# Will this change to a Trainium2 kernel pass its check?

The kernel runs 3 model parts in a row (starcoder3, gmlpb, pe) on the 8 cores of one Trainium2 chip. It is written with Tile and Bass and kept as a source tree under src/, which a build step joins into one file. The check builds it, runs it in the instruction-level simulator with the race detector on, and compares the outputs with a reference. The source before the change passes.

## The change

~~~diff
--- a/src/gmlp/enter.py
+++ b/src/gmlp/enter.py
@@ -44,7 +44,7 @@
             pe.wait(s.m["ghT"], s.m["win", b, side])
             for k in range(4):
                 for h in (0, 1):
-                    last = pe.e.matmul(ps[64 * h : 64 * h + 64, :256], lhsT=s.ghT[:, k], rhs=s.win[b][:, k, c + 256 * h : c + 256 * h + 256], start=False, stop=k == 3)
+                    last = pe.e.matmul(ps[64 * h : 64 * h + 64, :256], lhsT=s.ghT[:, k], rhs=s.win[b][:, c // 256 + h, k], start=False, stop=k == 3)
             act.wait(pe.mark(last), *s.m.get("uv_free", []))
             for h in (0, 1):
                 g = act.mark(act.e.activation(s.uv[to, 512 * j + 256 * h : 512 * j + 256 * h + 256], ps[64 * h : 64 * h + 64, :256], ACT.Gelu_apprx_tanh))
--- a/src/gmlp/gate.py
+++ b/src/gmlp/gate.py
@@ -58,7 +58,7 @@
     for k in range(12):
         pe.wait(thirds[k // 4])
         for h in (0, 1):
-            last = pe.e.matmul(ps[64 * h : 64 * h + 64, :256], lhsT=s.gpT[:, k], rhs=s.wout[b][:, k, 256 * h : 256 * h + 256], start=False, stop=k == 11)
+            last = pe.e.matmul(ps[64 * h : 64 * h + 64, :256], lhsT=s.gpT[:, k], rhs=s.wout[b][:, h, k], start=False, stop=k == 11)
     done = pe.mark(last)
     dve.wait(done)
     act.wait(done)
--- a/src/gmlp/order.py
+++ b/src/gmlp/order.py
@@ -7,39 +7,37 @@
     x, ready = s.y0[:64, :512], list(s.m["y0", 0])
     for b in (0, 1):
         enter.norm_in(s, b, x, ready)
-        if b == 0:
-            down.send(s, 0, 4, 1)
         fill(s, 11)
         enter.turn(s, b, ring)
         enter.seed(s, b, big)
         fill(s, 2)
         enter.project(s, b, big)
         if b == 0:
-            plan.load_win1(s, 1, (0, 1), [s.m["sv"], (s.pe, s.pe.n)])
-            down.own(s, 0, range(4, 5), s.down_ring, s.act)
+            plan.load_win(s, 1, 1, (0, 1), [s.m["sv"], (s.pe, s.pe.n)])
         else:
             down.settle(s)
-            down.send(s, 1, after=s.m["sv"])
-        fill(s, 8)
+            down.send(s, 0, 4, 1, after=s.m["sv"])
+            eplan.load(s, ("w_k", "w_q"), [s.m["sv"], s.m["wu_over"]])
+        fill(s, 7)
         pos.turn(s, b, ring)
-        fill(s, 8)
+        fill(s, 2)
         gate.mix(s, b, big)
         if b == 0:
-            plan.load_win1(s, 1, (2, 3), [s.m["gate"]])
-            plan.load_win1(s, 0, range(4), ())
+            plan.load_win(s, 1, 1, (2, 3), [s.m["gate"]])
+            plan.load_win(s, 1, 0, range(4), ())
             plan.load_rest1(s)
-            down.send_rows(s, 0, [s.m["gate"]])
+            eplan.load_bias(s)
         else:
-            down.send(s, 2, after=s.m["gate"])
+            down.own(s, 0, range(4, 5), s.down_ring, s.act)
         gate.seed(s, b, big, x, ready)
-        fill(s, 15)
+        fill(s, 12 - 2 * b)
         out = (s.gX, s.y1)[b]
         ready = gate.leave(s, b, s.banks.ring(1, 2, 3), out)
         x = out
-    eplan.load(s, ("w_up",), [s.m["gate"]])
+    eplan.load(s, ("w_v", "w_o"), [s.m["gate"]])
     gate.send(s, ready)
     down.settle(s)
-    eplan.load(s, ("w_down",), [s.m["all1", 0]])
+    eplan.load(s, ("w_up", "w_down"), [s.m["all1", 0]])
     eplan.load_scale(s, s.els, "ls_a", None)
     eplan.load_scale(s, s.elm, "ls_m", None)
     s.m["block1_over"] = [(s.pe, s.pe.n), (s.dve, s.dve.n), (s.act, s.act.n)]
--- a/src/gmlp/plan.py
+++ b/src/gmlp/plan.py
@@ -2,10 +2,13 @@
 from src.common.plan import region
 from src.gmlp.config import N
 def place(s):
-    s.win = [region(s, "F").take(f"win{b}", [128, 4, 3072]) for b in (0, 1)]
-    s.wout = [region(s, "C", 6144).take("wout0", [128, 12, 512]), region(s, "E", 15360).take("wout1", [128, 12, 512])]
+    s.win = [region(s, "F").take(f"win{b}", [128, 12, 4, 256]) for b in (0, 1)]
+    s.wout = [x.take(f"wout{b}", [128, 2, 12, 256]) for b, x in enumerate((region(s, "C", 6144), region(s, "E", 15360)))]
     d = region(s, "D")
     s.wpos_raw = d.take("wpos_raw", [128, 4, 512])
+    s.gs = [d.take(f"gs{b}", [128, 192]) for b in (0, 1)]
+    s.bs = [d.take(f"bs{b}", [128, 192]) for b in (0, 1)]
+    s.rows_a = d.take("rows_a", [128, 1024])
     old = region(s, "G", s.xown_byte)
     s.posT = [old.take(f"posT{b}", [128, 4, 512]) for b in (0, 1)]
     s.gX = d.take("gX", [64, 512])
@@ -13,34 +16,34 @@
     s.uv = d.take("uv", [128, 1536])
     s.sv, s.mixed = d.take("sv", [128, 4, 192]), d.take("mixed", [128, 4, 192])
     s.gate, s.gpT = d.take("gate", [64, 8, 192]), d.take("gpT", [128, 12, 64])
-    s.gs = [d.take(f"gs{b}", [128, 192]) for b in (0, 1)]
-    s.bs = [d.take(f"bs{b}", [128, 192]) for b in (0, 1)]
-    s.rows_a, s.rows_c = d.take("rows_a", [128, 1024]), region(s, "D", 28672).take("rows_c", [128, 1024])
-    s.y1 = region(s, "D", 27648).take("y1", [64, 512])
     s.gsm = d.take("gsm", [128, 48], F32)
+    d.at_ = max(d.at_, d.first + 20 * 1024)
+    s.rows_c, s.y1 = d.take("rows_c", [128, 1024]), d.take("y1", [64, 512])
+    assert d.at_ <= d.first + 24 * 1024
     s.bin_rows, s.bout_rows = [s.rows_a, s.rows_c], [s.rows_a[96:97, :512], s.rows_a[96:97, 512:]]
 def load_first(s, after):
     st, ins = s.stream, s.ins
-    s.m["win", 0, 0] = s.m["win", 0, 1] = st.slices(s.win[0], rows(ins[N + "w_in0"]), 1, after)
-    s.m["wout", 0] = st.slices(s.wout[0], rows(ins[N + "w_out0"]), 6)
+    s.sp.wait(*after)
+    for side in (1, 0):
+        load_win(s, 0, side, range(4), ())
+    for b in (0, 1):
+        s.m["wout", b] = [st.load(s.wout[b][:, h], rows(ins[N + f"w_out{b}"])[:, :, 256 * h : 256 * h + 256]) for h in (0, 1)]
 def _rows(s, out, b):
     return [s.stream.load(out[32 * i : 32 * i + 1, :], b[i * 1024 : (i + 1) * 1024].unsqueeze(0)) for i in range(3)]
-def load_second(s, up_over, quiet):
+def load_second(s, after):
     st, ins = s.stream, s.ins
-    s.sp.wait(*up_over)
+    s.sp.wait(*after)
     s.m["bin", 0] = _rows(s, s.rows_a, ins[N + "b_in0"])
-    s.sp.wait(*quiet)
     s.m["wpos", 0] = st.load(s.wpos_raw, rows(ins[N + "w_pos0"]))
     s.m["bout"] = [st.load(s.bout_rows[b], ins[N + f"b_out{b}"].unsqueeze(0)) for b in (0, 1)]
     s.m["gsbs"] = []
     for b in (0, 1):
         s.m["gsbs"] += [st.load(s.gs[b], ins[N + f"g_s{b}"].partition_broadcast(128)), st.load(s.bs[b], ins[N + f"b_s{b}"].partition_broadcast(128))]
-    s.m["wout", 1] = st.slices(s.wout[1], rows(ins[N + "w_out1"]), 6)
-def load_win1(s, side, ks, after):
+def load_win(s, b, side, ks, after):
     s.sp.wait(*after)
-    w, c = rows(s.ins[N + "w_in1"]), slice(1536 * side, 1536 * side + 1536)
+    w = rows(s.ins[N + f"w_in{b}"]).rearrange("p k (c f) -> p k c f", f=256)
     for k in ks:
-        s.m.setdefault(("win", 1, side), []).append(s.stream.load(s.win[1][:, k : k + 1, c], w[:, k : k + 1, c]))
+        s.m.setdefault(("win", b, side), []).append(s.stream.load(s.win[b][:, 6 * side : 6 * side + 6, k], w[:, k, 6 * side : 6 * side + 6]))
 def load_rest1(s):
     s.m["bin", 1] = _rows(s, s.rows_c, s.ins[N + "b_in1"])
     s.m["wpos", 1] = s.stream.load(s.wpos_raw, rows(s.ins[N + "w_pos1"]), s.m["pos_turned", 0])
--- a/src/gmlp/pos.py
+++ b/src/gmlp/pos.py
@@ -10,7 +10,7 @@
             last = pe.e.transpose(half(ps)[:, r * 128 : (r + 1) * 128], s.wpos_raw[:, p, r * 128 : (r + 1) * 128], s.c["ident"])
         done = pe.mark(last)
         reads.append(done)
-        clock.wait(done, s.m["residual_sent"], s.m["h_read"], s.m["folded", 0])
+        clock.wait(done, s.m["residual_sent"], s.m["h_read"], s.m["folded", 0, 0] if b else None)
         out, src = s.posT[b][:, :, p * 128 : (p + 1) * 128], half(ps)[:, :512].rearrange("p (r q) -> p r q", r=4)
         mark = clock.mark(clock.e.copy(out, src) if clock is s.act else clock.e.tensor_copy(out, src))
         ring.give(i, mark)
--- a/src/pe/mlp.py
+++ b/src/pe/mlp.py
@@ -7,7 +7,7 @@
         b, ps = ring.take(pe)
         pe.wait(s.m["e", "w_up"], s.m["eh2"])
         for k in range(8):
-            last = pe.e.matmul(ps[:, :T], lhsT=s.ew["w_up"][:, k, m * 128 : (m + 1) * 128], rhs=s.eh2[:, k], start=k == 0, stop=k == 7)
+            last = pe.e.matmul(ps[:, :T], lhsT=s.ew["w_up"][:, m, k], rhs=s.eh2[:, k], start=k == 0, stop=k == 7)
         blocks.append((b, ps[:, :T], pe.mark(last)))
     rstd, shift = s.espread[:, 0], s.espread[:, 1]
     dve.wait(*s.m["spread"], s.m["egw"])
@@ -29,7 +29,7 @@
             b, ps = ring.take(pe)
             pe.wait(s.m["e", "w_down"], s.m["ehid"])
             for k in range(4):
-                last = pe.e.matmul(ps, lhsT=s.ehid[:, k, t * 128 : (t + 1) * 128], rhs=s.ew["w_down"][:, k, j * 512 : (j + 1) * 512], start=k == 0, stop=k == 3)
+                last = pe.e.matmul(ps, lhsT=s.ehid[:, k, t * 128 : (t + 1) * 128], rhs=s.ew["w_down"][:, 2 * j : 2 * j + 2, k], start=k == 0, stop=k == 3)
             done = pe.mark(last)
             clock = s.dve if t % 2 else s.act
             clock.wait(done, *s.m["block1_over"])
--- a/src/pe/order.py
+++ b/src/pe/order.py
@@ -5,26 +5,26 @@
 from src.star.order import fill
 def run(s):
     B = s.banks.ring
-    own = lambda j, ring=s.down_ring, clock=s.act: down.own(s, j, range(5), ring, clock)
+    own = lambda j, ring: down.own(s, j, range(5), ring, s.act)
     consts.build_late(s)
     s.preload(ACT.Exp)
     qkv.tables(s, B(1, 2))
     fill(s, 31)
-    own(1)
     enter.own_columns(s, s.pid["pool"])
     plan.store_y1(s)
-    down.send(s, 3, after=s.m["all1", 0])
+    down.settle(s)
+    down.send(s, 1, after=s.m["all1", 0])
+    down.send_rows(s, 0)
+    down.send(s, 2)
     enter.normalise(s, [B(i) for i in (1, 2, 3, 4)])
-    down.send(s, 4)
     fill(s, 5)
     big, small = B(1, 2), B(3, 4)
-    sr, tr, mr = B(0, 7), B(3, 4), B(1)
+    sr, tr, mr = B(0, 2), B(3, 4), B(1)
     k, q = qkv.block(s, "w_k", big), qkv.block(s, "w_q", big)
     qkv.evacuate(s, "w_k", k, big, small)
     v = qkv.block(s, "w_v", big)
     qkv.evacuate(s, "w_q", q, big, small)
     qkv.evacuate(s, "w_v", v, big, small)
-    s.down_ring = B(5, 6, 2)
     for u in range(9):
         if u < 6:
             attend.scores(s, u, sr)
@@ -34,31 +34,40 @@
             attend.finish(s, u - 1)
         if u == 1:
             qkv.turn_v(s, small)
+        if u == 6:
+            down.settle(s)
+            down.send(s, 3)
         if u in (5, 8):
             attend.product(s, (u - 5) // 3, mr)
         if 2 <= u < 8:
             attend.turn(s, u - 2, tr)
     attend.send(s)
     s.preload(ACT.Gelu_apprx_tanh)
-    fill(s, 99)
-    down.settle(s)
-    own_ring, out_ring = B(0, 5), B(1, 2)
+    own_ring, out_ring = B(0, 1), B(2, 3)
+    own(1, own_ring)
     own(2, own_ring)
-    down.send_rows(s, 1, [s.m["emixall"]])
-    down.send(s, 5)
-    own(3, own_ring)
+    fill(s, 4)
     out.weight_sums(s, B(4))
     for t in range(3):
         out.tile(s, t, out_ring)
     out.send_stats(s)
-    out.send_x2(s, B(3))
-    own(4, own_ring)
-    out.statistics(s, [B(6), B(7)])
-    down.send_rows(s, 2, [s.m["eh2"]])
+    out.send_x2(s, B(4))
+    fill(s, 19)
+    out.statistics(s, [B(3), B(4)])
+    fill(s, 6)
+    down.settle(s)
+    down.send_rows(s, 1, [s.m["eh2"]])
+    down.send(s, 4)
+    own(3, own_ring)
+    fill(s, 99)
+    down.settle(s)
+    down.send(s, 5)
     mlp.up(s, B(1, 2, 3, 4))
     out.send_residual(s)
+    own(4, own_ring)
+    down.send_rows(s, 2)
+    mlp.down(s, B(4, 5, 6, 7))
     own(5, own_ring)
     down.send_rows(s, 3)
-    mlp.down(s, B(4, 5, 6, 7))
     mlp.own(s, B(1, 2))
 
--- a/src/pe/out.py
+++ b/src/pe/out.py
@@ -10,7 +10,7 @@
     pe.e.matmul(o, lhsT=s.c["ones"][0:1, :], rhs=s.ebo, start=True, stop=False)
     pe.wait(s.m["emixall"])
     for k in range(8):
-        last = pe.e.matmul(o, lhsT=s.emixall[:, k, t * 128 : (t + 1) * 128], rhs=s.ew["w_o"][:, k], start=False, stop=k == 7)
+        last = pe.e.matmul(o, lhsT=s.emixall[:, k, t * 128 : (t + 1) * 128], rhs=s.ew["w_o"][:, 0, k], start=False, stop=k == 7)
     done = pe.mark(last)
     slot, d = s.ehn.take(dve)
     dve.wait(done, s.m["els_a"], s.m["exown"])
@@ -45,7 +45,7 @@
     pe.wait(ready, s.m["e", "w_up"])
     for m in range(4):
         for k in range(8):
-            last = pe.e.matmul(ps[:, 2 * m : 2 * m + 2], lhsT=s.ew["w_up"][:, k, m * 128 : (m + 1) * 128], rhs=s.egb[:, k], start=k == 0, stop=k == 7)
+            last = pe.e.matmul(ps[:, 2 * m : 2 * m + 2], lhsT=s.ew["w_up"][:, m, k], rhs=s.egb[:, k], start=k == 0, stop=k == 7)
     done = pe.mark(last)
     dve.wait(done)
     dve.wait(dve.mark(dve.e.tensor_copy(s.egw, ps[:, :8].rearrange("p (m v) -> p m v", m=4))))
--- a/src/pe/plan.py
+++ b/src/pe/plan.py
@@ -5,7 +5,7 @@
 from src.pe.config import N, T, D, TILES
 def place(s):
     f, a, c, d = region(s, "F"), region(s, "A"), region(s, "C", 6144), region(s, "D")
-    s.ew = {n: a.take("e" + n, [128, k, m]) for n, k, m in (("w_k", 8, 128), ("w_q", 8, 128), ("w_v", 8, 128), ("w_o", 8, 128), ("w_up", 8, 512), ("w_down", 4, D))}
+    s.ew = {n: a.take("e" + n, sh) for n, sh in (("w_k", [128, 1, 8, 128]), ("w_q", [128, 1, 8, 128]), ("w_v", [128, 1, 8, 128]), ("w_o", [128, 1, 8, 128]), ("w_up", [128, 4, 8, 128]), ("w_down", [128, 4, 4, 256]))}
     s.all1 = c.take("all1", [128, 4, 512])
     s.emixall = c.take("emixall", [128, 8, T])
     s.els = c.take("els", [128, 128])
@@ -31,7 +31,7 @@
     s.elm = region(s, "E", 28672).take("elm", [48, D])
     s.ebo = region(s, "F", 24 * 1024 + 1536).take("ebo", [1, 128])
     s.all2 = [s.nc.dram_tensor(f"all2_{h}", [T, 512], s.y2.dtype) for h in range(2)]
-    s.out1 = s.nc.dram_tensor("out1", [512, 512], s.y2.dtype)
+    s.out1 = s.nc.dram_tensor("out1", [2, 512, 256], s.y2.dtype)
     g = region(s, "G", 2304, 4864)
     s.ecos, s.esin = g.take("ecos", [128, T]), g.take("esin", [128, T])
     s.eraw = [g.take(f"eraw{i}", [128, TILES, 32]) for i in range(2)]
@@ -47,13 +47,18 @@
     st, ins = s.stream, s.ins
     s.m["etab"] = [st.load(r, ins[N + n].rearrange("(p t) w -> p t w", p=128), after) for n, r in zip(("cos", "sin"), s.eraw)]
     s.m["ebo"] = st.load(s.ebo, ins[N + "b_o"].unsqueeze(0))
-    s.m["ebd"] = st.load(s.rows_c[96:97, :], ins[N + "b_down"].unsqueeze(0))
+def load_bias(s):
+    s.m["ebd"] = s.stream.load(s.rows_c[96:97, :], s.ins[N + "b_down"].unsqueeze(0))
 def load(s, names, after):
     s.sp.wait(*after)
     for n in names:
-        s.m["e", n] = s.stream.slices(s.ew[n], rows(s.ins[N + n]), 8)
+        w, src = s.ew[n], rows(s.ins[N + n])
+        f = w.shape[3]
+        s.m["e", n] = [s.stream.load(w[:, c], src[:, :, f * c : f * c + f]) for c in range(w.shape[1])]
 def load_scale(s, out, name, after):
     s.m["e" + name] = s.stream.load(out, s.ins[N + name].partition_broadcast(out.shape[0]), [after])
 def store_y1(s):
-    s.m["out1"] = s.stream.load(s.out1[:, :].rearrange("(i p) f -> p i f", p=128), s.all1, [s.m["all1", 0], s.m["all1", 3]])
+    ready = [s.m["all1", 0], s.m["all1", 3]]
+    for c in range(2):
+        s.m["out1"] = s.stream.load(s.out1[c].rearrange("(i p) f -> p i f", p=128), s.all1[:, :, 256 * c : 256 * c + 256], ready)
 
--- a/src/pe/qkv.py
+++ b/src/pe/qkv.py
@@ -11,7 +11,7 @@
     pe.wait(s.m["e", name])
     for k in (0, 4, 2, 6, 1, 5, 3, 7):
         pe.wait(s.m["ehT"][k])
-        last = pe.e.matmul(ps[:, :T], lhsT=s.ew[name][:, k], rhs=s.ehT[:, k], start=k == 0, stop=k == 7)
+        last = pe.e.matmul(ps[:, :T], lhsT=s.ew[name][:, 0, k], rhs=s.ehT[:, k], start=k == 0, stop=k == 7)
     return i, ps, pe.mark(last)
 def evacuate(s, name, acc, ring, rot_ring):
     i, ps, ready = acc
--- a/src/schedule.py
+++ b/src/schedule.py
@@ -50,9 +50,8 @@
 def finish(s, done):
     s.pool.wait(*s.exchange.last)
     s.pool.mark(s.pool.e.nop())
-    shown = {"out1": s.out1[:, :]}
-    for name, tensors in (("all0", s.all0), ("all2", s.all2)):
-        shown |= {(name, i): t[:, :] for i, t in enumerate(tensors)}
+    shown = {"out1": s.out1[:, :, :]}
+    shown |= {("all0", i): t[:, :, :] for i, t in enumerate(s.all0)} | {("all2", i): t[:, :] for i, t in enumerate(s.all2)}
     for key, t in shown.items():
         count, n = s.m[key]
         done[count.sem, n] = [t]
@@ -61,10 +60,12 @@
         done[e.sem, e.n] = []
     done[s.act.sem, s.act.n] = rest + [b[:] for b in s.arena.banks]
 def store(nc, s, outs):
+    by_columns = lambda t: t.rearrange("c t f -> t c f")
     for r, (f, n) in enumerate(down.ROWS):
-        nc.sync.dma_start(out=outs[0][:, f * 512 : (f + n) * 512], in_=s.all0[r][:, :])
+        out = outs[0][:, f * 512 : (f + n) * 512]
+        nc.sync.dma_start(out=out.rearrange("t (c f) -> t c f", f=256), in_=by_columns(s.all0[r][:, :, :]))
         if r == 0:
-            nc.sync.dma_start(out=outs[1], in_=s.out1[:, :])
+            nc.sync.dma_start(out=outs[1].rearrange("t (c f) -> t c f", f=256), in_=by_columns(s.out1[:, :, :]))
     for h in range(2):
         nc.sync.dma_start(out=outs[2][:, 512 * h : 512 * h + 512], in_=s.all2[h][:, :])
 
--- a/src/star/config.py
+++ b/src/star/config.py
@@ -4,5 +4,5 @@
 SCALE = 0.088388348
 A, B = (0, 384), (384, 256)
 PASSES = (A, B)
-CHUNKS = ((0, 2), (2, 3))
+CHUNKS = ((0, 2), (2, 2), (4, 1))
 
--- a/src/star/down.py
+++ b/src/star/down.py
@@ -6,18 +6,21 @@
 ROWS = ((0, 1), (1, 2), (3, 2), (5, 1))
 def place(s):
     b = region(s, "B")
-    s.wd = [b.take(f"wd{j}", [128, 6, 512]) for j in range(6)]
+    s.wd = [b.take(f"wd{j}", [128, 2, 6, 256]) for j in range(6)]
     s.bd80 = region(s, "E").take("bd80", [80, D])
     s.part = [region(s, "E", 5120 * (j % SLOTS)).take(f"part{j}", [128, TILES, 512]) for j in range(6)]
-    s.got = [region(s, "G", s.xown_byte).take("got0", [128, TILES, 512])]
+    s.got = [region(s, "G", s.xown_byte + 4096).take("got0", [128, TILES, 512])]
     s.got += [region(s, "B", 6144 * (j - 1)).take(f"got{j}", [128, TILES, 512]) for j in range(1, 5)]
     s.got += [region(s, "D", 14336).take("got5", [128, TILES, 512])]
     s.y0 = region(s, "C").take("y0", [80, D])
-    s.all0 = [s.nc.dram_tensor(f"all0_{r}", [640, 512 * n], s.y0.dtype) for r, (_, n) in enumerate(ROWS)]
-def load(s, after):
+    s.all0 = [s.nc.dram_tensor(f"all0_{r}", [2 * n, 640, 256], s.y0.dtype) for r, (_, n) in enumerate(ROWS)]
+def load(s, blocks, after):
+    s.sp.wait(*after)
+    for j in blocks:
+        c = 512 * j
+        s.m["wd", j] = [s.stream.load(s.wd[j][:, h], rows(s.ins[N + "w_down"])[:, :, c + 256 * h : c + 256 * h + 256]) for h in range(2)]
+def load_bias(s, after):
     s.m["bd80"] = s.stream.load(s.bd80, s.ins[N + "b_down"].partition_broadcast(80), after)
-    w = rows(s.ins[N + "w_down"])
-    s.m["wd"] = [s.stream.load(s.wd[j], w[:, :, 512 * j : 512 * j + 512]) for j in range(6)]
 def send_residual(s):
     s.m["x2s"] = s.exchange.scatter("x2", s.x2s, s.x2, "R (S p) i f -> S (i p) R f", [s.m["x2", t] for t in range(TILES)])
     s.m["residual_sent"] = s.exchange.read
@@ -29,11 +32,11 @@
     pe = s.pe
     c = next(i for i, (f, n) in enumerate(CHUNKS) if f <= t < f + n)
     b, ps = ring.take(pe)
-    pe.wait(s.m["hid", c], s.m["wd"][j])
+    pe.wait(s.m["hid", c], s.m["wd", j])
     for k in range(6):
         if k:
             yield
-        last = pe.e.matmul(ps, lhsT=s.hid[:, k, t * 128 : (t + 1) * 128], rhs=s.wd[j][:, k], start=k == 0, stop=k == 5)
+        last = pe.e.matmul(ps, lhsT=s.hid[:, k, t * 128 : (t + 1) * 128], rhs=s.wd[j][:, :, k], start=k == 0, stop=k == 5)
     done = pe.mark(last)
     def empty():
         over = (s.m["mixall_read"], s.m.get("x2b"), s.m["part_sent", j - SLOTS] if j >= SLOTS else None)
@@ -64,11 +67,11 @@
     out, src = s.y0[first:rows, js], ps[first:]
     done = clock.mark(clock.e.copy(out, src) if clock is s.act else clock.e.tensor_copy(out, src))
     ring.give(b, done)
-    s.m["folded", j] = mark
+    s.m["folded", j, tiles[0]] = mark
     s.m["y0", j] = [*s.m.get(("y0", j), []), done]
 def send_rows(s, r, after=()):
     f, w = ROWS[r]
-    out = s.all0[r][:, :].rearrange("(i s p) f -> s i p f", s=8, p=16)
+    out = s.all0[r][:, :, :].rearrange("c (i s p) f -> s i p c f", s=8, p=16)
     ready = [*(m for j in range(f, f + w) for m in s.m["y0", j]), *after]
     s.m["all0", r] = s.exchange.to_root(f"y0_{r}", lambda rank: [(out[rank], s.y0[:, f * 512 : (f + w) * 512])], ready)
 
--- a/src/star/order.py
+++ b/src/star/order.py
@@ -107,6 +107,8 @@
     wo = B(0, 1)
     for _ in range(5):
         next(s.attention)
+    kv_over = [*(s.m["acc", 1, j] for j in range(3)), s.m["vT", 1], s.m["kv_read", 1], s.m["rows_gone"]]
+    s.sp.wait(*kv_over)
     for t in range(5):
         for third, _ in enumerate(out.tile(s, t, wo)):
             next(s.attention, None)
@@ -115,45 +117,50 @@
         norm2.send_stats(s, t)
         if t:
             norm2.normalise(s, t - 1)
+        if t < 4:
+            down.load(s, [t], [s.m["mixall", t]])
     s.preload(ACT.Gelu_apprx_tanh)
     s.m["mixall_read"] = [(s.pe, s.pe.n)]
     attention_over = [(s.pe, s.pe.n), (s.dve, s.dve.n), (s.act, s.act.n), (s.pool, s.pool.n), *s.m["mix_read"]]
+    down.load_bias(s, s.m["mixall_read"])
+    down.load(s, [4], ())
     ring = B(2, 3, 4)
-    up.block(s, 0, 0, ring)
-    norm2.turn(s, 2, s.flip_ring)
-    norm2.normalise(s, 4)
-    up.block(s, 0, 1, ring)
-    norm2.turn(s, 3, s.flip_ring)
-    up.block(s, 0, 2, ring)
-    norm2.turn(s, 4, s.flip_ring)
-    down.send_residual(s)
-    for m in range(3, 6):
-        up.block(s, 0, m, ring)
-    down.load(s, [s.m["h2", 4], *s.m["mixall_read"], *(s.m["acc", 1, j] for j in range(3)), s.m["vT", 1], s.m["kv_read", 1]])
-    gplan.load_first(s, attention_over)
-    down.add_bias(s)
     s.down_ring = B(5, 6, 7, 0)
     for m in range(6):
-        up.block(s, 1, m, ring)
-        if m == 4:
-            for t in range(2):
-                _partial(s, t)
+        _whole(s, up.block(s, 0, m, ring))
+        if m < 3:
+            norm2.turn(s, 2 + m, s.flip_ring)
+        if m == 0:
+            norm2.normalise(s, 4)
+        if m == 2:
+            down.send_residual(s)
+    up0_over = [(s.pe, s.pe.n)]
+    down.load(s, [5], [s.m["h2", 4]])
+    gplan.load_first(s, attention_over)
+    gplan.load_second(s, up0_over)
+    eplan.load_early(s, [(s.act, s.act.n)])
+    down.add_bias(s)
+    for m in range(6):
+        _whole(s, up.block(s, 1, m, ring))
+        if m == 1:
+            for t in (0, 1):
+                _whole(s, down.partial(s, 0, t, s.down_ring, (s.dve, s.act)[t]))
             down.send(s, 0, 0, 2)
-    up_over = [(s.pe, s.pe.n), (s.act, s.act.n)]
     for t in (2, 3):
-        _partial(s, t)
+        _whole(s, down.partial(s, 0, t, s.down_ring, (s.dve, s.act)[t - 2]))
     down.send(s, 0, 2, 2)
-    gplan.load_second(s, up_over, s.m["got", 0])
-    eplan.load_early(s, up_over)
-    eplan.load(s, ("w_k", "w_q", "w_v", "w_o"), ())
     s.bulk = _bulk(s)
-    fill(s, 11)
+    fill(s, 13)
     down.own(s, 0, range(4), s.down_ring, s.act)
-def _partial(s, t):
-    for _ in down.partial(s, 0, t, s.down_ring, (s.dve, s.act)[t % 2]):
+def _whole(s, steps):
+    for _ in steps:
         pass
     down.settle(s)
 def _bulk(s):
+    for m in range(6):
+        down.settle(s)
+        yield from up.block(s, 2, m, s.down_ring)
+    s.m["wu_over"] = (s.pe, s.pe.n)
     for j, t in [(0, 4)] + [(j, t) for j in range(1, 6) for t in range(5)]:
         down.settle(s)
         yield from down.partial(s, j, t, s.down_ring, s.act)
--- a/src/star/up.py
+++ b/src/star/up.py
@@ -15,10 +15,15 @@
     b, ps = ring.take(pe)
     pe.wait(*(s.m["h2", t] for t in range(f, f + n)))
     for k in range(24):
+        if k and k % 4 == 0:
+            yield
         pe.wait(s.m["wu"][k])
         last = pe.e.matmul(ps[:, :w], lhsT=s.wu[:, k, m * 128 : (m + 1) * 128], rhs=s.h2[:, f : f + n, k // 3, k % 3], start=k == 0, stop=k == 23)
     done = pe.mark(last)
-    act.wait(done)
-    s.m["hid", c] = act.mark(act.e.activation(s.hid[:, m, t0 : t0 + w], ps[:, :w], ACT.Gelu_apprx_tanh, bias=col(s, N + "b_up", m), scale=1.0))
-    ring.give(b, s.m["hid", c])
+    def empty():
+        act.wait(done)
+        s.m["hid", c] = act.mark(act.e.activation(s.hid[:, m, t0 : t0 + w], ps[:, :w], ACT.Gelu_apprx_tanh, bias=col(s, N + "b_up", m), scale=1.0))
+        ring.give(b, s.m["hid", c])
+    s.unsettled = empty
+    yield
 
~~~

## Review

The change reshapes weight tiles in regions A, B, C, E and F, moves tiles in regions D and G, reorders loads and sends, and splits the up projection into three chunks. What does src/star/order.py run, in which order, and where do the attention, bulk and load steps stand before the change?

~~~text
$ cat -n src/star/order.py | sed -n '85,164p'
85	    s.attention = units
86	def _small_loads(s):
87	    raw = Count(s.tc, "tables_raw")
88	    for t, n in ((s.ga, "g_a"), (s.ba, "b_a")):
89	        raw.add(s.act.e.dma_start(out=t, in_=s.ins[N + n].rearrange("(p k) -> p k", p=128)), 16)
90	    for t, n in zip(s.raw_tables, ("cos", "sin")):
91	        s.m["tables_raw"] = raw.add(s.act.e.dma_start(out=t, in_=s.ins[N + n].rearrange("(p t) w -> p t w", p=128)), 16)
92	def _units(s):
93	    for u in range(18):
94	        if u < 15:
95	            attend.scores(s, u, s.score_ring)
96	            attend.start(s, u, s.score_ring)
97	        if u >= 3 and u % 3 == 2:
98	            attend.product(s, (u - 5) // 3, s.mix_ring)
99	            attend.send(s, (u - 5) // 3)
100	        if 1 <= u < 16:
101	            attend.finish(s, u - 1)
102	        if 2 <= u < 17:
103	            attend.turn(s, u - 2, s.flip_ring)
104	        yield
105	def back(s):
106	    B = s.banks.ring
107	    wo = B(0, 1)
108	    for _ in range(5):
109	        next(s.attention)
110	    for t in range(5):
111	        for third, _ in enumerate(out.tile(s, t, wo)):
112	            next(s.attention, None)
113	            if t in (2, 3) and third == 0:
114	                norm2.turn(s, t - 2, s.flip_ring)
115	        norm2.send_stats(s, t)
116	        if t:
117	            norm2.normalise(s, t - 1)
118	    s.preload(ACT.Gelu_apprx_tanh)
119	    s.m["mixall_read"] = [(s.pe, s.pe.n)]
120	    attention_over = [(s.pe, s.pe.n), (s.dve, s.dve.n), (s.act, s.act.n), (s.pool, s.pool.n), *s.m["mix_read"]]
121	    ring = B(2, 3, 4)
122	    up.block(s, 0, 0, ring)
123	    norm2.turn(s, 2, s.flip_ring)
124	    norm2.normalise(s, 4)
125	    up.block(s, 0, 1, ring)
126	    norm2.turn(s, 3, s.flip_ring)
127	    up.block(s, 0, 2, ring)
128	    norm2.turn(s, 4, s.flip_ring)
129	    down.send_residual(s)
130	    for m in range(3, 6):
131	        up.block(s, 0, m, ring)
132	    down.load(s, [s.m["h2", 4], *s.m["mixall_read"], *(s.m["acc", 1, j] for j in range(3)), s.m["vT", 1], s.m["kv_read", 1]])
133	    gplan.load_first(s, attention_over)
134	    down.add_bias(s)
135	    s.down_ring = B(5, 6, 7, 0)
136	    for m in range(6):
137	        up.block(s, 1, m, ring)
138	        if m == 4:
139	            for t in range(2):
140	                _partial(s, t)
141	            down.send(s, 0, 0, 2)
142	    up_over = [(s.pe, s.pe.n), (s.act, s.act.n)]
143	    for t in (2, 3):
144	        _partial(s, t)
145	    down.send(s, 0, 2, 2)
146	    gplan.load_second(s, up_over, s.m["got", 0])
147	    eplan.load_early(s, up_over)
148	    eplan.load(s, ("w_k", "w_q", "w_v", "w_o"), ())
149	    s.bulk = _bulk(s)
150	    fill(s, 11)
151	    down.own(s, 0, range(4), s.down_ring, s.act)
152	def _partial(s, t):
153	    for _ in down.partial(s, 0, t, s.down_ring, (s.dve, s.act)[t % 2]):
154	        pass
155	    down.settle(s)
156	def _bulk(s):
157	    for j, t in [(0, 4)] + [(j, t) for j in range(1, 6) for t in range(5)]:
158	        down.settle(s)
159	        yield from down.partial(s, j, t, s.down_ring, s.act)
160	def fill(s, n):
161	    down.settle(s)
162	    for _ in range(n):
163	        next(s.bulk, None)
~~~

How do partial, send, own and settle in src/star/down.py use tiles, banks and marks before the change?

~~~text
$ cat -n src/star/down.py | sed -n '1,80p'
1	from src.common.fold import fold
2	from src.common.kit import ALU, rows
3	from src.common.plan import region
4	from src.star.config import N, CHUNKS, TILES, D
5	SLOTS = 3
6	ROWS = ((0, 1), (1, 2), (3, 2), (5, 1))
7	def place(s):
8	    b = region(s, "B")
9	    s.wd = [b.take(f"wd{j}", [128, 6, 512]) for j in range(6)]
10	    s.bd80 = region(s, "E").take("bd80", [80, D])
11	    s.part = [region(s, "E", 5120 * (j % SLOTS)).take(f"part{j}", [128, TILES, 512]) for j in range(6)]
12	    s.got = [region(s, "G", s.xown_byte).take("got0", [128, TILES, 512])]
13	    s.got += [region(s, "B", 6144 * (j - 1)).take(f"got{j}", [128, TILES, 512]) for j in range(1, 5)]
14	    s.got += [region(s, "D", 14336).take("got5", [128, TILES, 512])]
15	    s.y0 = region(s, "C").take("y0", [80, D])
16	    s.all0 = [s.nc.dram_tensor(f"all0_{r}", [640, 512 * n], s.y0.dtype) for r, (_, n) in enumerate(ROWS)]
17	def load(s, after):
18	    s.m["bd80"] = s.stream.load(s.bd80, s.ins[N + "b_down"].partition_broadcast(80), after)
19	    w = rows(s.ins[N + "w_down"])
20	    s.m["wd"] = [s.stream.load(s.wd[j], w[:, :, 512 * j : 512 * j + 512]) for j in range(6)]
21	def send_residual(s):
22	    s.m["x2s"] = s.exchange.scatter("x2", s.x2s, s.x2, "R (S p) i f -> S (i p) R f", [s.m["x2", t] for t in range(TILES)])
23	    s.m["residual_sent"] = s.exchange.read
24	def add_bias(s):
25	    x = s.x2s.rearrange("p R f -> p (R f)")
26	    s.dve.wait(s.m["x2s"], s.m["bd80"])
27	    s.m["x2b"] = s.dve.mark(s.dve.e.tensor_tensor(x, x, s.bd80, ALU.add))
28	def partial(s, j, t, ring, clock):
29	    pe = s.pe
30	    c = next(i for i, (f, n) in enumerate(CHUNKS) if f <= t < f + n)
31	    b, ps = ring.take(pe)
32	    pe.wait(s.m["hid", c], s.m["wd"][j])
33	    for k in range(6):
34	        if k:
35	            yield
36	        last = pe.e.matmul(ps, lhsT=s.hid[:, k, t * 128 : (t + 1) * 128], rhs=s.wd[j][:, k], start=k == 0, stop=k == 5)
37	    done = pe.mark(last)
38	    def empty():
39	        over = (s.m["mixall_read"], s.m.get("x2b"), s.m["part_sent", j - SLOTS] if j >= SLOTS else None)
40	        clock.wait(done, *over)
41	        out = s.part[j][:, t]
42	        mark = clock.mark(clock.e.copy(out, ps) if clock is s.act else clock.e.tensor_copy(out, ps))
43	        ring.give(b, mark)
44	        s.m["partial", j, t] = mark
45	    s.unsettled = empty
46	    yield
47	def settle(s):
48	    empty, s.unsettled = s.unsettled, None
49	    if empty:
50	        empty()
51	def send(s, j, t0=0, n=TILES, after=None):
52	    marks = [s.m["partial", j, t] for t in range(t0, t0 + n)]
53	    if (j, t0) == (0, 0):
54	        marks.append(s.exchange.signal("free", [s.m["residual_sent"], *s.m["h_read"]]))
55	    tiles = slice(t0, t0 + n)
56	    mark = s.exchange.scatter(f"dn{j}_{t0}", s.got[j][:, tiles], s.part[j][:, tiles], "R (S p) i f -> S (R p) i f", [*marks, after])
57	    s.m.setdefault(("got", j), []).append(mark)
58	    s.m.setdefault(("part_sent", j), []).append(s.exchange.read)
59	def own(s, j, tiles, ring, clock):
60	    js, first, rows = slice(j * 512, (j + 1) * 512), 16 * tiles[0], 16 * (tiles[-1] + 1)
61	    res = s.x2s.rearrange("p R f -> p (R f)")[:rows, js]
62	    b, ps, mark = fold(s, s.got[j], tiles, rows, s.m["got", j], ring, res, s.m["x2b"])
63	    clock.wait(mark)
64	    out, src = s.y0[first:rows, js], ps[first:]
65	    done = clock.mark(clock.e.copy(out, src) if clock is s.act else clock.e.tensor_copy(out, src))
66	    ring.give(b, done)
67	    s.m["folded", j] = mark
68	    s.m["y0", j] = [*s.m.get(("y0", j), []), done]
69	def send_rows(s, r, after=()):
70	    f, w = ROWS[r]
71	    out = s.all0[r][:, :].rearrange("(i s p) f -> s i p f", s=8, p=16)
72	    ready = [*(m for j in range(f, f + w) for m in s.m["y0", j]), *after]
73	    s.m["all0", r] = s.exchange.to_root(f"y0_{r}", lambda rank: [(out[rank], s.y0[:, f * 512 : (f + w) * 512])], ready)
~~~

The diff and those lines showed that _bulk gains six up blocks, that part tiles j and j-3 share bytes in region E, and that the down ring holds banks 5, 6, 7 and 0 from src/star/order.py line 135. The new sr ring holds banks 0 and 2, and bank 0 is in that down ring too. Where do the fills fall in src/pe/order.py?

~~~text
$ cat -n src/pe/order.py | sed -n '1,64p'
1	from src.common import consts
2	from src.common.kit import ACT
3	from src.pe import attend, enter, mlp, out, plan, qkv
4	from src.star import down
5	from src.star.order import fill
6	def run(s):
7	    B = s.banks.ring
8	    own = lambda j, ring=s.down_ring, clock=s.act: down.own(s, j, range(5), ring, clock)
9	    consts.build_late(s)
10	    s.preload(ACT.Exp)
11	    qkv.tables(s, B(1, 2))
12	    fill(s, 31)
13	    own(1)
14	    enter.own_columns(s, s.pid["pool"])
15	    plan.store_y1(s)
16	    down.send(s, 3, after=s.m["all1", 0])
17	    enter.normalise(s, [B(i) for i in (1, 2, 3, 4)])
18	    down.send(s, 4)
19	    fill(s, 5)
20	    big, small = B(1, 2), B(3, 4)
21	    sr, tr, mr = B(0, 7), B(3, 4), B(1)
22	    k, q = qkv.block(s, "w_k", big), qkv.block(s, "w_q", big)
23	    qkv.evacuate(s, "w_k", k, big, small)
24	    v = qkv.block(s, "w_v", big)
25	    qkv.evacuate(s, "w_q", q, big, small)
26	    qkv.evacuate(s, "w_v", v, big, small)
27	    s.down_ring = B(5, 6, 2)
28	    for u in range(9):
29	        if u < 6:
30	            attend.scores(s, u, sr)
31	            attend.start(s, u, sr)
32	            fill(s, 3)
33	        if 1 <= u < 7:
34	            attend.finish(s, u - 1)
35	        if u == 1:
36	            qkv.turn_v(s, small)
37	        if u in (5, 8):
38	            attend.product(s, (u - 5) // 3, mr)
39	        if 2 <= u < 8:
40	            attend.turn(s, u - 2, tr)
41	    attend.send(s)
42	    s.preload(ACT.Gelu_apprx_tanh)
43	    fill(s, 99)
44	    down.settle(s)
45	    own_ring, out_ring = B(0, 5), B(1, 2)
46	    own(2, own_ring)
47	    down.send_rows(s, 1, [s.m["emixall"]])
48	    down.send(s, 5)
49	    own(3, own_ring)
50	    out.weight_sums(s, B(4))
51	    for t in range(3):
52	        out.tile(s, t, out_ring)
53	    out.send_stats(s)
54	    out.send_x2(s, B(3))
55	    own(4, own_ring)
56	    out.statistics(s, [B(6), B(7)])
57	    down.send_rows(s, 2, [s.m["eh2"]])
58	    mlp.up(s, B(1, 2, 3, 4))
59	    out.send_residual(s)
60	    own(5, own_ring)
61	    down.send_rows(s, 3)
62	    mlp.down(s, B(4, 5, 6, 7))
63	    mlp.own(s, B(1, 2))
~~~

src/pe/order.py fills 3 bulk steps after each scores. Which lines of the whole source fill, settle, or take from the down ring?

~~~text
$ grep -rnE 'down_ring|s\.bulk|fill\(|settle\(|unsettled' src
src/pe/order.py:8:    own = lambda j, ring=s.down_ring, clock=s.act: down.own(s, j, range(5), ring, clock)
src/pe/order.py:12:    fill(s, 31)
src/pe/order.py:19:    fill(s, 5)
src/pe/order.py:27:    s.down_ring = B(5, 6, 2)
src/pe/order.py:32:            fill(s, 3)
src/pe/order.py:43:    fill(s, 99)
src/pe/order.py:44:    down.settle(s)
src/common/consts.py:3:def fill(s, t, value, *cuts):
src/common/consts.py:15:    s.m["ident"] = fill(s, t["ident"], 0.0, (eq, 1.0, 0, [[-1, 128]], 1))
src/common/consts.py:16:    s.m["ones"] = fill(s, t["ones"], 1.0)
src/common/consts.py:17:    s.m["rot_half"] = fill(s, t["rot_half"], 0.0, (eq, -1.0, -64, [[-1, 128]], 1), (eq, 1.0, 64, [[-1, 128]], 1))
src/common/consts.py:18:    s.m["diag"] = fill(s, t["diag"], 0.0, (ge, HIDDEN, 0, [[-1, 128]], 1))
src/common/consts.py:19:    s.m["edge"] = fill(s, t["edge"], 0.0, (gt, HIDDEN, 0, [[1, 128]], -1))
src/gmlp/order.py:6:    ring, big, s.down_ring = s.banks.ring(1, 2), s.banks.ring(3, 4, 0), s.banks.ring(5, 6, 7)
src/gmlp/order.py:12:        fill(s, 11)
src/gmlp/order.py:15:        fill(s, 2)
src/gmlp/order.py:19:            down.own(s, 0, range(4, 5), s.down_ring, s.act)
src/gmlp/order.py:21:            down.settle(s)
src/gmlp/order.py:23:        fill(s, 8)
src/gmlp/order.py:25:        fill(s, 8)
src/gmlp/order.py:35:        fill(s, 15)
src/gmlp/order.py:41:    down.settle(s)
src/star/down.py:45:    s.unsettled = empty
src/star/down.py:47:def settle(s):
src/star/down.py:48:    empty, s.unsettled = s.unsettled, None
src/star/order.py:19:    s.turn_ring, s.unsettled = B(5, 6, 7), None
src/star/order.py:135:    s.down_ring = B(5, 6, 7, 0)
src/star/order.py:149:    s.bulk = _bulk(s)
src/star/order.py:150:    fill(s, 11)
src/star/order.py:151:    down.own(s, 0, range(4), s.down_ring, s.act)
src/star/order.py:153:    for _ in down.partial(s, 0, t, s.down_ring, (s.dve, s.act)[t % 2]):
src/star/order.py:155:    down.settle(s)
src/star/order.py:158:        down.settle(s)
src/star/order.py:159:        yield from down.partial(s, j, t, s.down_ring, s.act)
src/star/order.py:160:def fill(s, n):
src/star/order.py:161:    down.settle(s)
src/star/order.py:163:        next(s.bulk, None)
~~~

src/gmlp/order.py line 6 sets the down ring to banks 5, 6, 7, so bank 0 stays clear of the bulk from there on; the bank hazard looks likely closed. Chunk 2 of up now runs in the bulk, and got0 moves by 4096 in G. Where does src/star/norm2.py place h2, who reads hown, and what is h_read?

~~~text
$ cat -n src/star/norm2.py | sed -n '1,80p'
1	from src.common import norm
2	from src.common.banks import half
3	from src.common.clock import Ring
4	from src.common.kit import F32, ALU
5	from src.common.plan import region
6	from src.common.vectors import col
7	from src.star.config import N, TILES, D
8	def place(s):
9	    t = region(s, "G", 2304, 2304 + 2560)
10	    s.norm_st = t.take("norm_st", [128, TILES, 2], F32)
11	    s.norm_got = [t.take(f"norm_got{i}", [128, 8, 2], F32) for i in range(TILES)]
12	    s.norm_c = [t.take(f"norm_c{i}", [128, 7], F32) for i in range(TILES)]
13	    s.hn = Ring([t.take(f"hn{i}", [128, 384]) for i in range(2)])
14	    s.hown = [s.g.take(f"hown{i}", [128, 3, 128]) for i in range(TILES)]
15	    s.h2 = region(s, "D").take("h2", [128, TILES, 8, 3, 128])
16	def send_stats(s, t):
17	    s.m["stats", t] = s.exchange.gather(f"st{t}", s.norm_got[t], s.norm_st[:, t], "R p t -> S p R t", [s.m["x2", t]])
18	def normalise(s, t):
19	    dve, c = s.dve, s.norm_c[t]
20	    norm.finish1(s, s.norm_got[t], c, D, s.m["stats", t])
21	    slot, hn = s.hn.take(dve)
22	    mark = dve.mark(dve.e.tensor_scalar(hn, s.x2[:, t], c[:, 0:1], c[:, 3:4], ALU.subtract, ALU.mult))
23	    s.m["hn", t] = (slot, hn, mark)
24	def turn(s, t, ring):
25	    pe = s.pe
26	    slot, hn, mark = s.m["hn", t]
27	    b, ps = ring.take(pe)
28	    pe.wait(mark)
29	    for m in range(3):
30	        last = pe.e.transpose(half(ps)[:, m * 128 : (m + 1) * 128], hn[:, m * 128 : (m + 1) * 128], s.c["ident"])
31	    done = pe.mark(last)
32	    s.hn.give(slot, done)
33	    s.dve.wait(done)
34	    for m in range(3):
35	        mark = s.dve.mark(s.dve.e.tensor_scalar(s.hown[t][:, m], half(ps)[:, m * 128 : (m + 1) * 128], col(s, N + "g_m", m), col(s, N + "b_m", m), ALU.mult, ALU.add))
36	    ring.give(b, mark)
37	    s.m["h2", t] = s.exchange.gather(f"h{t}", s.h2[:, t], s.hown[t], "R p h t -> S p R h t", [mark])
38	    s.m["h_read"] = [*s.m.get("h_read", []), s.exchange.read]
~~~

src/star/norm2.py line 15 places h2 at D 0 with 5*8*3*128*2 = 30720 bytes, tile 4 from 24576. What stands in the whole of src/gmlp/plan.py before the change, the tiles of region D among it?

~~~text
$ cat -n src/gmlp/plan.py | sed -n '1,50p'
1	from src.common.kit import F32, rows
2	from src.common.plan import region
3	from src.gmlp.config import N
4	def place(s):
5	    s.win = [region(s, "F").take(f"win{b}", [128, 4, 3072]) for b in (0, 1)]
6	    s.wout = [region(s, "C", 6144).take("wout0", [128, 12, 512]), region(s, "E", 15360).take("wout1", [128, 12, 512])]
7	    d = region(s, "D")
8	    s.wpos_raw = d.take("wpos_raw", [128, 4, 512])
9	    old = region(s, "G", s.xown_byte)
10	    s.posT = [old.take(f"posT{b}", [128, 4, 512]) for b in (0, 1)]
11	    s.gX = d.take("gX", [64, 512])
12	    s.gxn, s.ghT = d.take("gxn", [64, 512]), d.take("ghT", [128, 4, 64])
13	    s.uv = d.take("uv", [128, 1536])
14	    s.sv, s.mixed = d.take("sv", [128, 4, 192]), d.take("mixed", [128, 4, 192])
15	    s.gate, s.gpT = d.take("gate", [64, 8, 192]), d.take("gpT", [128, 12, 64])
16	    s.gs = [d.take(f"gs{b}", [128, 192]) for b in (0, 1)]
17	    s.bs = [d.take(f"bs{b}", [128, 192]) for b in (0, 1)]
18	    s.rows_a, s.rows_c = d.take("rows_a", [128, 1024]), region(s, "D", 28672).take("rows_c", [128, 1024])
19	    s.y1 = region(s, "D", 27648).take("y1", [64, 512])
20	    s.gsm = d.take("gsm", [128, 48], F32)
21	    s.bin_rows, s.bout_rows = [s.rows_a, s.rows_c], [s.rows_a[96:97, :512], s.rows_a[96:97, 512:]]
22	def load_first(s, after):
23	    st, ins = s.stream, s.ins
24	    s.m["win", 0, 0] = s.m["win", 0, 1] = st.slices(s.win[0], rows(ins[N + "w_in0"]), 1, after)
25	    s.m["wout", 0] = st.slices(s.wout[0], rows(ins[N + "w_out0"]), 6)
26	def _rows(s, out, b):
27	    return [s.stream.load(out[32 * i : 32 * i + 1, :], b[i * 1024 : (i + 1) * 1024].unsqueeze(0)) for i in range(3)]
28	def load_second(s, up_over, quiet):
29	    st, ins = s.stream, s.ins
30	    s.sp.wait(*up_over)
31	    s.m["bin", 0] = _rows(s, s.rows_a, ins[N + "b_in0"])
32	    s.sp.wait(*quiet)
33	    s.m["wpos", 0] = st.load(s.wpos_raw, rows(ins[N + "w_pos0"]))
34	    s.m["bout"] = [st.load(s.bout_rows[b], ins[N + f"b_out{b}"].unsqueeze(0)) for b in (0, 1)]
35	    s.m["gsbs"] = []
36	    for b in (0, 1):
37	        s.m["gsbs"] += [st.load(s.gs[b], ins[N + f"g_s{b}"].partition_broadcast(128)), st.load(s.bs[b], ins[N + f"b_s{b}"].partition_broadcast(128))]
38	    s.m["wout", 1] = st.slices(s.wout[1], rows(ins[N + "w_out1"]), 6)
39	def load_win1(s, side, ks, after):
40	    s.sp.wait(*after)
41	    w, c = rows(s.ins[N + "w_in1"]), slice(1536 * side, 1536 * side + 1536)
42	    for k in ks:
43	        s.m.setdefault(("win", 1, side), []).append(s.stream.load(s.win[1][:, k : k + 1, c], w[:, k : k + 1, c]))
44	def load_rest1(s):
45	    s.m["bin", 1] = _rows(s, s.rows_c, s.ins[N + "b_in1"])
46	    s.m["wpos", 1] = s.stream.load(s.wpos_raw, rows(s.ins[N + "w_pos1"]), s.m["pos_turned", 0])
~~~

got3 lies at B 12288, on wd2, which a peer reads until bulk step 102. Which exchanges and signals stand in the source between all1 and send 3?

~~~text
$ grep -rnE 'exchange\.(gather|scatter|signal|to_root|to_group|read)|pool\.wait|pool\.mark' src
src/pe/mlp.py:40:        s.m["egot", j] = s.exchange.scatter(f"edn{j}", s.egot[:, :, j * 512 : (j + 1) * 512], s.epart[:, :, j * 512 : (j + 1) * 512], "R (S p) i f -> S (R p) i f", marks)
src/pe/mlp.py:52:        s.m["all2", j] = s.exchange.to_root(f"y2_{j}", lambda rank: [(out[rank], s.y2[:, js])], [mark])
src/pe/enter.py:8:    s.pool.wait(s.m["all1", 0], s.m["block1_over"])
src/pe/enter.py:9:    s.m["exown"] = s.pool.mark(s.pool.e.tensor_copy(s.exown, from_))
src/pe/attend.py:36:    s.m["emixall"] = s.exchange.gather("emix", s.emixall, s.emix, "R p t -> S p R t", [s.m["emix", h] for h in (0, 1)])
src/pe/out.py:25:    s.m["est"] = s.exchange.gather("est", s.egot_st, s.est, "R p i t -> S p R i t", [s.m["ex2", t] for t in range(TILES)])
src/pe/out.py:27:    s.m["ex2s"] = s.exchange.scatter("ex2", s.ex2s, s.ex2, "R (S p) i f -> S (i p) R f", [s.m["ex2", t] for t in range(TILES)])
src/pe/out.py:39:    s.m["eh2"] = s.exchange.gather("eh", s.eh2, s.ehown, "R p t -> S p R t", [mark])
src/schedule.py:51:    s.pool.wait(*s.exchange.last)
src/schedule.py:52:    s.pool.mark(s.pool.e.nop())
src/common/norm.py:16:    s.pool.wait(s.dve.mark(s.dve.e.tensor_scalar(v, v, EPS, None, ALU.add)), s.m["half"])
src/common/norm.py:18:    return s.pool.mark(s.pool.e.tensor_tensor(y, v, half, ALU.pow))
src/common/consts.py:5:    mark = pool.mark(pool.e.memset(t, value))
src/common/consts.py:7:        pool.wait(mark)
src/common/consts.py:8:        mark = pool.mark(pool.e.affine_select(out=t, in_=t, compare_op=op, fill=fill_, base=base, pattern=pattern, channel_multiplier=mult))
src/common/consts.py:23:    mark = pool.mark(pool.e.memset(t, 0.0))
src/common/consts.py:25:        pool.wait(mark)
src/common/consts.py:26:        mark = pool.mark(pool.e.affine_select(out=two[:, :, e], in_=two[:, :, e], compare_op=ALU.not_equal, fill=sign, base=-1 if e == 0 else 0, pattern=[[-2, 64]], channel_multiplier=1))
src/common/fold.py:5:    mark = pool.mark(pool.e.memset(comb, 0.0))
src/common/fold.py:8:        pool.wait(mark)
src/common/fold.py:9:        mark = pool.mark(pool.e.affine_select(out=t, in_=t, compare_op=ALU.not_equal, fill=1.0, base=-16 * r, pattern=[[-1, 16]], channel_multiplier=1))
src/common/exchange.py:13:        self.pool.wait(self.last[i])
src/common/exchange.py:18:        self.pool.wait(*after)
src/common/exchange.py:25:        self.pool.wait(*after)
src/gmlp/gate.py:30:    s.m["gate"] = s.exchange.scatter(f"gate{b}", s.gate, s.mixed, "R (S p) i f -> S (i p) R f", marks)
src/gmlp/gate.py:31:    s.m["mixed_free"] = [s.exchange.read]
src/gmlp/gate.py:71:        s.m["all1", first] = s.exchange.gather(f"y1_{first}", out, in_, "R (i p) f -> S (R p) i f", ready, p=16)
src/gmlp/enter.py:65:    s.m["sv"] = s.exchange.scatter(f"sv{b}", s.sv, v, "R (i p) (S f) -> S (R p) i f", [done], p=16)
src/gmlp/enter.py:66:    s.m["v_sent"] = s.exchange.read
src/star/down.py:22:    s.m["x2s"] = s.exchange.scatter("x2", s.x2s, s.x2, "R (S p) i f -> S (i p) R f", [s.m["x2", t] for t in range(TILES)])
src/star/down.py:23:    s.m["residual_sent"] = s.exchange.read
src/star/down.py:54:        marks.append(s.exchange.signal("free", [s.m["residual_sent"], *s.m["h_read"]]))
src/star/down.py:56:    mark = s.exchange.scatter(f"dn{j}_{t0}", s.got[j][:, tiles], s.part[j][:, tiles], "R (S p) i f -> S (R p) i f", [*marks, after])
src/star/down.py:58:    s.m.setdefault(("part_sent", j), []).append(s.exchange.read)
src/star/down.py:73:    s.m["all0", r] = s.exchange.to_root(f"y0_{r}", lambda rank: [(out[rank], s.y0[:, f * 512 : (f + w) * 512])], ready)
src/star/norm2.py:17:    s.m["stats", t] = s.exchange.gather(f"st{t}", s.norm_got[t], s.norm_st[:, t], "R p t -> S p R t", [s.m["x2", t]])
src/star/norm2.py:37:    s.m["h2", t] = s.exchange.gather(f"h{t}", s.h2[:, t], s.hown[t], "R p h t -> S p R h t", [mark])
src/star/norm2.py:38:    s.m["h_read"] = [*s.m.get("h_read", []), s.exchange.read]
src/star/order.py:18:    s.m["half"] = s.pool.mark(s.pool.e.memset(s.half, -0.5))
src/star/attend.py:61:    s.m["mixall", t] = s.exchange.gather(f"mix{t}", s.mixall[t], s.mix[t], "R p h t -> S p R h t", [s.m["mix", t]])
(44 lines in all)
~~~

The transfers of src/common/exchange.py wait on the pool engine, and its wait lists are local marks or arrivals. Between src/gmlp/gate.py line 71 (all1) and src/pe/attend.py line 36 (emixall), no gather is listed; one to_root and three scatters of src/star/down.py remain. At all1 the bulk stands at 13+34+32=79, wd2's last step being 102. Which receives, if any, does src/pe/enter.py wait for in own_columns and normalise, between all1 and the send of part 3?

~~~text
$ cat -n src/pe/enter.py | sed -n '1,40p'
1	from src.common import norm
2	from src.common.banks import half
3	from src.common.kit import ALU, ACT
4	from src.common.vectors import col
5	from src.pe.config import N, TILES
6	def own_columns(s, pid):
7	    from_ = s.all1[:, 0:TILES, s.ds((pid % 4) * 128, 128)]
8	    s.pool.wait(s.m["all1", 0], s.m["block1_over"])
9	    s.m["exown"] = s.pool.mark(s.pool.e.tensor_copy(s.exown, from_))
10	def normalise(s, rings):
11	    dve, pe, act = s.dve, s.pe, s.act
12	    dve.wait(s.m["all1", 0], s.m["block1_over"])
13	    for t in range(TILES):
14	        last = dve.e.bn_stats(s.eln[:, t, 0:6], s.all1[:, t])
15	    dve.wait(dve.mark(last))
16	    for t in range(TILES):
17	        last = dve.e.bn_aggr(s.eln[:, t, 6:8], s.eln[:, t, 0:6])
18	    norm.rsqrt(s, s.eln[:, :, 7], s.esmall[:, 0], s.esmall[:, 1], [dve.mark(last)])
19	    banks = [r.take(pe) for r in rings]
20	    for t in range(TILES):
21	        slot, xn = s.exn.take(dve)
22	        mark = dve.mark(dve.e.tensor_scalar(xn, s.all1[:, t], s.eln[:, t, 6:7], s.esmall[:, 0, t : t + 1], ALU.subtract, ALU.mult))
23	        pe.wait(mark)
24	        for k in range(4):
25	            last = pe.e.transpose(half(banks[k][1])[:, t * 128 : (t + 1) * 128], xn[:, k * 128 : (k + 1) * 128], s.c["ident"])
26	        done = pe.mark(last)
27	        s.exn.give(slot, done)
28	    act.wait(s.m["block1_over"])
29	    s.m["ehT"] = [None] * 8
30	    for k in range(4):
31	        e = dve if k % 2 else act
32	        e.wait(done)
33	        for kk in (k, k + 4):
34	            out, src, g, b = s.ehT[:, kk], half(banks[k][1])[:, :384], col(s, N + "g_a", kk), col(s, N + "b_a", kk)
35	            ins = act.e.activation(out, src, ACT.Identity, bias=b, scale=g) if e is act else dve.e.tensor_scalar(out, src, g, b, ALU.mult, ALU.add)
36	            s.m["ehT"][kk] = e.mark(ins)
37	        rings[k].give(banks[k][0], s.m["ehT"][k + 4])
~~~

The bulk step at all1 decides which wd tiles a peer may still read. Where in src/gmlp/gate.py do leave and send mark y1?

~~~text
$ cat -n src/gmlp/gate.py | sed -n '34,80p'
34	    s.pe.wait(s.m["bout"], *ready)
35	    for lhsT, rhs in ((s.c["ones"][96:97, :P], s.bout_rows[b]), (s.c["ident"][:P, :P], x)):
36	        for h in (0, 1):
37	            s.pe.e.matmul(ps[64 * h : 64 * h + 64, :256], lhsT=lhsT, rhs=rhs[:, 256 * h : 256 * h + 256], start=rhs is not x, stop=False)
38	def leave(s, b, ring, out):
39	    dve, pe, act = s.dve, s.pe, s.act
40	    u, gate, thirds = s.uv[:P, :], s.gate.rearrange("p R f -> p (R f)"), []
41	    dve.wait(s.m["gate"], s.m["gelu"])
42	    for j in range(3):
43	        c = slice(512 * j, 512 * j + 512)
44	        mark = dve.mark(dve.e.tensor_tensor(u[:, c], u[:, c], gate[:, c], ALU.mult))
45	        i, ps = ring.take(pe)
46	        pe.wait(mark)
47	        for k in range(4):
48	            last = pe.e.transpose(half(ps)[:, k * 64 : (k + 1) * 64], u[:, (4 * j + k) * 128 : (4 * j + k + 1) * 128], s.c["ident"][:P, :P])
49	        done = pe.mark(last)
50	        clock = (act, act, dve)[j]
51	        clock.wait(done)
52	        dst, src = s.gpT[:, 4 * j : 4 * j + 4], half(ps)[:, :256].rearrange("p (k t) -> p k t", k=4)
53	        thirds.append(clock.mark(clock.e.copy(dst, src) if clock is act else clock.e.tensor_copy(dst, src)))
54	        ring.give(i, thirds[-1])
55	    s.m["uv_free"] = [done, s.m["v_sent"]]
56	    i, ps = s.m["out_bank"]
57	    pe.wait(s.m["wout", b])
58	    for k in range(12):
59	        pe.wait(thirds[k // 4])
60	        for h in (0, 1):
61	            last = pe.e.matmul(ps[64 * h : 64 * h + 64, :256], lhsT=s.gpT[:, k], rhs=s.wout[b][:, k, 256 * h : 256 * h + 256], start=False, stop=k == 11)
62	    done = pe.mark(last)
63	    dve.wait(done)
64	    act.wait(done)
65	    marks = [dve.mark(dve.e.tensor_copy(out[:, :256], ps[:P, :256])), act.mark(act.e.copy(out[:, 256:], ps[P:, :256]))]
66	    ring.give(i, *marks)
67	    return marks
68	def send(s, ready):
69	    for first, n in ((0, 3), (3, 1)):
70	        out, in_ = s.all1[:, first : first + n], s.y1[16 * first : 16 * (first + n)]
71	        s.m["all1", first] = s.exchange.gather(f"y1_{first}", out, in_, "R (i p) f -> S (R p) i f", ready, p=16)
~~~

src/pe/enter.py waits for all1 and block1_over and no later arrival; src/gmlp/gate.py lines 44 to 65 make y1 from tensor work behind the fill. Do src/pe/attend.py's scores, start, finish, product and turn wait on anything from another core before send 3?

~~~text
$ cat -n src/pe/attend.py | sed -n '1,40p'
1	from src.common import softmax
2	from src.pe.config import HEAD, T, TILES, UNITS
3	def scores(s, u, ring):
4	    h, t = UNITS[u]
5	    pe = s.pe
6	    b, ps = ring.take(pe)
7	    pe.wait(s.m["w_q"], s.m["w_k"])
8	    last = pe.e.matmul(ps[:, :T], lhsT=s.eq[HEAD[h], t * 128 : (t + 1) * 128], rhs=s.ek[HEAD[h], :], start=True, stop=True)
9	    s.m["es", u] = (b, ps, pe.mark(last))
10	def start(s, u, ring):
11	    b, ps, mark = s.m["es", u]
12	    s.m["estarted", u] = softmax.start(s, b, ps, T, mark, ring, s.e_soft)
13	def finish(s, u):
14	    s.m["ep", u] = softmax.finish(s, s.m["estarted", u], s.e_soft)
15	def turn(s, u, ring):
16	    h, t = UNITS[u]
17	    clock = s.dve if u % 2 else s.act
18	    if t == 0:
19	        s.epT_now, s.m["epT"] = s.epT.open(), []
20	    i, pT, credit = s.epT_now
21	    clock.wait(*credit)
22	    s.m["epT"].append(softmax.turn(s, *s.m["ep", u], TILES, pT[:, :, t * 128 : (t + 1) * 128], ring, clock, s.e_soft))
23	def product(s, h, ring):
24	    pe, hs = s.pe, HEAD[h]
25	    slot, pT, _ = s.epT_now
26	    b, ps = ring.take(pe)
27	    pe.wait(*s.m["epT"], s.m["ev"])
28	    for k in range(TILES):
29	        last = pe.e.matmul(ps[hs, :T], lhsT=s.ev[:, k, hs], rhs=pT[:, k], start=k == 0, stop=k == TILES - 1)
30	    done = pe.mark(last)
31	    s.epT.give(slot, done)
32	    s.dve.wait(done)
33	    s.m["emix", h] = s.dve.mark(s.dve.e.tensor_copy(s.emix[hs, :], ps[hs, :T]))
34	    ring.give(b, s.m["emix", h])
35	def send(s):
36	    s.m["emixall"] = s.exchange.gather("emix", s.emixall, s.emix, "R p t -> S p R t", [s.m["emix", h] for h in (0, 1)])
~~~

Also between all1 and send 3 stand the calls into src/pe/qkv.py. Do tables, block, evacuate and turn_v wait on an arrival from another core?

~~~text
$ cat -n src/pe/qkv.py | sed -n '1,44p'
1	from src.common import rope
2	from src.common.banks import half
3	from src.common.kit import ALU
4	from src.common.vectors import col
5	from src.pe.config import N, SCALE, T, TILES
6	def tables(s, ring):
7	    s.m["etables"] = rope.tables(s, s.eraw, s.m["etab"], TILES, 32, False, s.ewide, ring, (s.ecos, s.esin))
8	def block(s, name, ring):
9	    pe = s.pe
10	    i, ps = ring.take(pe)
11	    pe.wait(s.m["e", name])
12	    for k in (0, 4, 2, 6, 1, 5, 3, 7):
13	        pe.wait(s.m["ehT"][k])
14	        last = pe.e.matmul(ps[:, :T], lhsT=s.ew[name][:, k], rhs=s.ehT[:, k], start=k == 0, stop=k == 7)
15	    return i, ps, pe.mark(last)
16	def evacuate(s, name, acc, ring, rot_ring):
17	    i, ps, ready = acc
18	    dve = s.dve
19	    bias = col(s, N + "b" + name[1:])
20	    dve.wait(ready)
21	    if name == "w_v":
22	        s.m["evT"] = dve.mark(dve.e.tensor_scalar(s.evT, ps[:, :T], bias, None, ALU.add))
23	        ring.give(i, s.m["evT"])
24	        return
25	    slot, q = s.e_rope[0].take(dve)
26	    mark = dve.mark(dve.e.tensor_scalar(q, ps[:, :T], bias, SCALE if name == "w_q" else 1.0, ALU.add, ALU.mult))
27	    ring.give(i, mark)
28	    out = s.eq if name == "w_q" else s.ek
29	    done = rope.apply(s, s.c["rot_pair"], s.m["rot_pair"], q, mark, s.ecos, s.esin, s.m["etables"], out, rot_ring, s.e_rope[1:])
30	    s.e_rope[0].give(slot, done)
31	    s.m[name] = done
32	def turn_v(s, ring):
33	    i, ps = ring.take(s.pe)
34	    s.pe.wait(s.m["evT"])
35	    for t in range(TILES):
36	        last = s.pe.e.transpose(half(ps)[:, t * 128 : (t + 1) * 128], s.evT[:, t * 128 : (t + 1) * 128], s.c["ident"])
37	    done = s.pe.mark(last)
38	    s.act.wait(done)
39	    s.m["ev"] = s.act.mark(s.act.e.copy(s.ev, half(ps)[:, :T].rearrange("p (t f) -> p t f", t=TILES)))
40	    ring.give(i, s.m["ev"])
~~~

src/pe/qkv.py lines 6 to 40 and src/pe/attend.py lines 3 to 34 name no arrival from a peer beside loads and local marks. Across the receiver's bytes the wd2 hazard stays without an order. Does the check report an access pair on region B, between got3 arriving and wd2 being read?

## Verdict

1. The change inserts 36 up steps into the bulk and retimes fills and sends; got3 (B 6144*2=12288) still overlays wd2 (B 12288 to 18432).
2. Banks: src/gmlp/order.py line 6 moves the bulk to 5, 6, 7, so sr on 0 and 2 is free of it.
3. Region D: h2 tile 4 starts at 24576; the moved gmlp tiles end at 24256.
4. got0: tiles 0 to 3 cover posT1 exactly, which waits folded 0,0; the free signal covers x2 and hown.
5. part3 waits for the three sends of part0, all issued by step 60.
6. Before: 11+44+44=99 steps preceded all1; block 3 ended at 6+90=96, so all1 proved every peer finished with wd2 before send 3.
7. Now: 13+34+32=79 steps precede all1. wd1 ends at 72, so send 2 is ordered; wd2 is read in steps 73 to 102, up to the fill of 31 in src/pe/order.py.
8. Send 3 waits for local part3 marks, and its pool order for all1. No peer arrival is awaited between (src/pe/enter.py, qkv.py, attend.py; emixall comes later). Send 4 follows eh2 and is ordered.
9. A peer's got3 write and the receiver's wd2 reads have no order, so the detector likely reports this. Still open: the DMA shapes.

Forecast: data race.

## The check

~~~text
tile_stack_starcoder3_gmlpb_pe.py: 39 modules, 1837 lines
E   concourse.bass_interp.WorkerRaceCondition: Worker process crashed during simulation: 1 (exit code 1), 2 (exit code 1), 3 (exit code 1), 4 (exit code 1), 6 (exit code 1), 7 (exit code 1), 8 (exit code 1)
E   Worker 1 raised bass_rust.RaceCondition: Multi-core race on timed_kernel/got3_210: prior op issued by core 0, current op issued by core 6 (detected on core 0)
E   WRITE(timed_kernel/got3_210) without proper synchronization with prior op READ(timed_kernel/wd2_196) which is core 0 PE instruction #1394, but this WRITE is only synchronized with core 0 PE instructions through #1370.
E   Prior Instruction I-17524 :  PE Matmult wait:S[act]>=147 out=[dt.float32@bank7_set:[[512, 128], [1, 512]]] in=[dt.bfloat16@timed_kernel/wd2_196_set:[[3072, 128], [1536, 2], [1, 256]], dt.bfloat16@timed_kernel/hid_171_set+512:[[3840, 128], [1, 128]]] start_tensor_calc=True stop_tensor_calc=False tile_size=(128, 128) tile_position=(0, 0)  layer=timed_kernel
E   Current Instruction I-20571 :  PL RemoteDMABroadcastHostgenTriggerAnt wait:S[act]>=168 out=[dt.bfloat16@timed_kernel/got3_210_set:[[2560, 128], [1, 2560]]] in=[dt.bfloat16@timed_kernel/part3_204_set:[[2560, 128], [1, 2560]]] contiguous_bytes=5120 remote_sem=155 remote_sem_name=x_dn3_0 local_sem_update=SyncUpdate(sync_type='semaphore', id=117, ant_name='sent1', update_mode='sem-add-imm', update_value=16, update_reg=None) src_stride_d=4194304 src_stride_i=262144 src_stride_j=0 dst_stride_s=4194304 dst_stride_i=262144 dst_stride_j=0 dim_i=16 dim_j=1 dst_shared=False cce=0 cce_dtype=0 replica_group_size=8 port_peer_only=False  layer=timed_kernel
E   Prior READ AP: PhysicalAccessPattern(ap=[[3072, 128], [1536, 2], [1, 256]], offset=0, dtype=dt.bfloat16, dynamic_ap_info=None, memref='timed_kernel/wd2_196', memsetref='timed_kernel/wd2_196_set', shape_register=None, bass_ap=None)
E   Current WRITE AP: PhysicalAccessPattern(ap=[[2560, 16], [1, 2560]], offset=245760, dtype=dt.bfloat16, dynamic_ap_info=None, memref='timed_kernel/got3_210', memsetref='timed_kernel/got3_210_set', shape_register=None, bass_ap=None)
E   Shadow view of prior READ:1869
E   Shadow view of current WRITE:2136
E   Prior Instruction Traceback:
E     File "test_sim_stack_starcoder3_gmlpb_pe.py", line 1161, in test_tile_stack_starcoder3_gmlpb_pe
E       _rtest()
E     File "test_sim_stack_starcoder3_gmlpb_pe.py", line 867, in test_tile_stack_starcoder3_gmlpb_pe
E       _ret = tile_stack_starcoder3_gmlpb_pe_kernel(tc, ins, outs)
E     File "src/main.py:16, in tile_stack_starcoder3_gmlpb_pe_kernel
E       schedule__run(tc, {k: whole(v) for k, v in ins.items()}, [whole(o) for o in outs])
E     File "src/schedule.py:24, in schedule__run
E       pe_order__run(s)
E     File "src/pe/order.py:12, in pe_order__run
E       star_order__fill(s, 31)
E     File "src/star/order.py:170, in star_order__fill
E       next(s.bulk, None)
E     File "src/star/order.py:166, in star_order___bulk
E       yield from star_down__partial(s, j, t, s.down_ring, s.act)
E     File "src/star/down.py:39, in star_down__partial
E       last = pe.e.matmul(ps, lhsT=s.hid[:, k, t * 128 : (t + 1) * 128], rhs=s.wd[j][:, :, k], start=k == 0, stop=k == 5)
E   Current Instruction Traceback:
E     File "test_sim_stack_starcoder3_gmlpb_pe.py", line 1161, in test_tile_stack_starcoder3_gmlpb_pe
E       _rtest()
E     File "test_sim_stack_starcoder3_gmlpb_pe.py", line 867, in test_tile_stack_starcoder3_gmlpb_pe
E       _ret = tile_stack_starcoder3_gmlpb_pe_kernel(tc, ins, outs)
E     File "src/main.py:16, in tile_stack_starcoder3_gmlpb_pe_kernel
E       schedule__run(tc, {k: whole(v) for k, v in ins.items()}, [whole(o) for o in outs])
E     File "src/schedule.py:24, in schedule__run
E       pe_order__run(s)
E     File "src/pe/order.py:39, in pe_order__run
E       star_down__send(s, 3)
E     File "src/star/down.py:59, in star_down__send
E       mark = s.exchange.scatter(f"dn{j}_{t0}", s.got[j][:, tiles], s.part[j][:, tiles], "R (S p) i f -> S (R p) i f", [*marks, after])
E     File "src/common/exchange.py:32, in scatter
...
E       self.pool.e.remote_dma_broadcast_einops(out, in_, arrived.sem, lane.sem, sizes=sizes or None, **form)
E     File "concourse/bass.py", line 830, in remote_dma_broadcast_einops
E   (The other workers' errors are in this exception's `raised`, and on stderr.)
1 failed
~~~

## Finding the cause

The check named core 6's write into got3 and core 0's tensor read of wd2 inside the fill of 31, as points 7 and 9 of the verdict had it. Arrival of got2 would prove that each sender has ended block 2. How does Clock.wait treat nested lists of marks, and None?

~~~text
$ cat -n src/common/clock.py | sed -n '1,45p'
1	class Count:
2	    def __init__(self, tc, name):
3	        self.name, self.sem, self.n = name, tc.alloc_semaphore(name), 0
4	    def add(self, ins, by=1):
5	        ins.then_inc(self.sem, by)
6	        return self.expect(by)
7	    def expect(self, by):
8	        self.n += by
9	        return (self, self.n)
10	class Clock(Count):
11	    def __init__(self, tc, engine, name):
12	        super().__init__(tc, name)
13	        self.e, self.seen = engine, {}
14	    def wait(self, *marks):
15	        for mark in marks:
16	            if mark is None:
17	                continue
18	            if isinstance(mark, list):
19	                self.wait(*mark)
20	                continue
21	            count, n = mark
22	            if self.seen.get(count.name, 0) < n:
23	                self.e.wait_ge(count.sem, n)
24	                self.seen[count.name] = n
25	    def mark(self, ins):
26	        return self.add(ins)
27	class Ring:
28	    def __init__(self, slots):
29	        self.slots, self.credit, self.n = slots, [[] for _ in slots], 0
30	    def take(self, clock):
31	        i, slot, marks = self.open()
32	        clock.wait(*marks)
33	        return i, slot
34	    def open(self):
35	        i = self.n % len(self.slots)
36	        self.n += 1
37	        marks, self.credit[i] = self.credit[i], None
38	        assert marks is not None, "the slot's last readers come later in the program"
39	        return i, self.slots[i], marks
40	    def give(self, i, *marks):
41	        self.credit[i] = [*(self.credit[i] or []), *marks]
~~~

The check pointed to src/pe/order.py line 39 for the write and line 12 for the fill. In the changed file, do send 1, send 2 and send 3 stand in that order on the pool engine?

~~~text
$ cat -n src/pe/order.py | sed -n '6,74p'
6	def run(s):
7	    B = s.banks.ring
8	    own = lambda j, ring: down.own(s, j, range(5), ring, s.act)
9	    consts.build_late(s)
10	    s.preload(ACT.Exp)
11	    qkv.tables(s, B(1, 2))
12	    fill(s, 31)
13	    enter.own_columns(s, s.pid["pool"])
14	    plan.store_y1(s)
15	    down.settle(s)
16	    down.send(s, 1, after=s.m["all1", 0])
17	    down.send_rows(s, 0)
18	    down.send(s, 2)
19	    enter.normalise(s, [B(i) for i in (1, 2, 3, 4)])
20	    fill(s, 5)
21	    big, small = B(1, 2), B(3, 4)
22	    sr, tr, mr = B(0, 2), B(3, 4), B(1)
23	    k, q = qkv.block(s, "w_k", big), qkv.block(s, "w_q", big)
24	    qkv.evacuate(s, "w_k", k, big, small)
25	    v = qkv.block(s, "w_v", big)
26	    qkv.evacuate(s, "w_q", q, big, small)
27	    qkv.evacuate(s, "w_v", v, big, small)
28	    for u in range(9):
29	        if u < 6:
30	            attend.scores(s, u, sr)
31	            attend.start(s, u, sr)
32	            fill(s, 3)
33	        if 1 <= u < 7:
34	            attend.finish(s, u - 1)
35	        if u == 1:
36	            qkv.turn_v(s, small)
37	        if u == 6:
38	            down.settle(s)
39	            down.send(s, 3)
40	        if u in (5, 8):
41	            attend.product(s, (u - 5) // 3, mr)
42	        if 2 <= u < 8:
43	            attend.turn(s, u - 2, tr)
44	    attend.send(s)
45	    s.preload(ACT.Gelu_apprx_tanh)
46	    own_ring, out_ring = B(0, 1), B(2, 3)
47	    own(1, own_ring)
48	    own(2, own_ring)
49	    fill(s, 4)
50	    out.weight_sums(s, B(4))
51	    for t in range(3):
52	        out.tile(s, t, out_ring)
53	    out.send_stats(s)
54	    out.send_x2(s, B(4))
55	    fill(s, 19)
56	    out.statistics(s, [B(3), B(4)])
57	    fill(s, 6)
58	    down.settle(s)
59	    down.send_rows(s, 1, [s.m["eh2"]])
60	    down.send(s, 4)
61	    own(3, own_ring)
62	    fill(s, 99)
63	    down.settle(s)
64	    down.send(s, 5)
65	    mlp.up(s, B(1, 2, 3, 4))
66	    out.send_residual(s)
67	    own(4, own_ring)
68	    down.send_rows(s, 2)
69	    mlp.down(s, B(4, 5, 6, 7))
70	    own(5, own_ring)
71	    down.send_rows(s, 3)
72	    mlp.own(s, B(1, 2))
~~~

In the changed src/star/down.py, does partial mark part2 on an engine that waited for the tensor reads of wd2, and does send keep got's mark as a list?

~~~text
$ cat -n src/star/down.py | sed -n '28,76p'
28	    x = s.x2s.rearrange("p R f -> p (R f)")
29	    s.dve.wait(s.m["x2s"], s.m["bd80"])
30	    s.m["x2b"] = s.dve.mark(s.dve.e.tensor_tensor(x, x, s.bd80, ALU.add))
31	def partial(s, j, t, ring, clock):
32	    pe = s.pe
33	    c = next(i for i, (f, n) in enumerate(CHUNKS) if f <= t < f + n)
34	    b, ps = ring.take(pe)
35	    pe.wait(s.m["hid", c], s.m["wd", j])
36	    for k in range(6):
37	        if k:
38	            yield
39	        last = pe.e.matmul(ps, lhsT=s.hid[:, k, t * 128 : (t + 1) * 128], rhs=s.wd[j][:, :, k], start=k == 0, stop=k == 5)
40	    done = pe.mark(last)
41	    def empty():
42	        over = (s.m["mixall_read"], s.m.get("x2b"), s.m["part_sent", j - SLOTS] if j >= SLOTS else None)
43	        clock.wait(done, *over)
44	        out = s.part[j][:, t]
45	        mark = clock.mark(clock.e.copy(out, ps) if clock is s.act else clock.e.tensor_copy(out, ps))
46	        ring.give(b, mark)
47	        s.m["partial", j, t] = mark
48	    s.unsettled = empty
49	    yield
50	def settle(s):
51	    empty, s.unsettled = s.unsettled, None
52	    if empty:
53	        empty()
54	def send(s, j, t0=0, n=TILES, after=None):
55	    marks = [s.m["partial", j, t] for t in range(t0, t0 + n)]
56	    if (j, t0) == (0, 0):
57	        marks.append(s.exchange.signal("free", [s.m["residual_sent"], *s.m["h_read"]]))
58	    tiles = slice(t0, t0 + n)
59	    mark = s.exchange.scatter(f"dn{j}_{t0}", s.got[j][:, tiles], s.part[j][:, tiles], "R (S p) i f -> S (R p) i f", [*marks, after])
60	    s.m.setdefault(("got", j), []).append(mark)
61	    s.m.setdefault(("part_sent", j), []).append(s.exchange.read)
62	def own(s, j, tiles, ring, clock):
63	    js, first, rows = slice(j * 512, (j + 1) * 512), 16 * tiles[0], 16 * (tiles[-1] + 1)
64	    res = s.x2s.rearrange("p R f -> p (R f)")[:rows, js]
65	    b, ps, mark = fold(s, s.got[j], tiles, rows, s.m["got", j], ring, res, s.m["x2b"])
66	    clock.wait(mark)
67	    out, src = s.y0[first:rows, js], ps[first:]
68	    done = clock.mark(clock.e.copy(out, src) if clock is s.act else clock.e.tensor_copy(out, src))
69	    ring.give(b, done)
70	    s.m["folded", j, tiles[0]] = mark
71	    s.m["y0", j] = [*s.m.get(("y0", j), []), done]
72	def send_rows(s, r, after=()):
73	    f, w = ROWS[r]
74	    out = s.all0[r][:, :, :].rearrange("c (i s p) f -> s i p c f", s=8, p=16)
75	    ready = [*(m for j in range(f, f + w) for m in s.m["y0", j]), *after]
76	    s.m["all0", r] = s.exchange.to_root(f"y0_{r}", lambda rank: [(out[rank], s.y0[:, f * 512 : (f + w) * 512])], ready)
~~~

Clock.wait in src/common/clock.py lines 16 to 20 skips None and unrolls lists. Send 2 (line 18) stands ahead of send 3 (line 39), and src/star/down.py lines 43 to 47 mark part2 after its matmuls. Does the check pass if send 3 waits for got2's arrival?

The message names core 6 writing got3 on core 0 (src/pe/order.py line 39) against core 0's matmul on wd2 (line 12's fill). got3 lies at B 12288, on wd2. The change cuts the steps before all1 to 13+34+32=79, while block 2 needs steps 73 to 102, so all1, the last arrival that orders send 3, no longer proves that peers have finished with wd2. Before, 99 steps preceded all1 and block 3 ended at 96; the change also moved block 2 from steps 37 to 66 to steps 73 to 102 by adding 36 up steps. A peer issues send 2 after all its part2 marks, and each mark follows that tile's wd2 matmuls. The arrival of got2 from every core therefore gives the missing order, without moving send 3.

~~~diff
--- a/src/pe/order.py
+++ b/src/pe/order.py
@@ -36,7 +36,7 @@
             qkv.turn_v(s, small)
         if u == 6:
             down.settle(s)
-            down.send(s, 3)
+            down.send(s, 3, after=s.m["got", 2])
         if u in (5, 8):
             attend.product(s, (u - 5) // 3, mr)
         if 2 <= u < 8:
~~~

The race between got3 and wd2 should go, because the pool engine now holds the arrival of got2 from all cores when it issues send 3. No cycle is expected, since send 2 waits for nothing that follows send 3. The check likely passes; an unread pair on region B remains the main doubt.

~~~text
tile_stack_starcoder3_gmlpb_pe.py: 39 modules, 1837 lines
Relative error of output 0 in the simulator: 5.228e-03
Relative error of output 1 in the simulator: 7.930e-03
Relative error of output 2 in the simulator: 8.590e-03
1 passed
~~~

## Why

In src/star/down.py, got3 starts at byte 12288 of region B, on the bytes of wd2. Before the change, block 2 took bulk steps 37 to 66, and 99 steps preceded all1. The change puts 36 up steps ahead, so block 2 takes steps 73 to 102; with its new fills, 79 steps precede all1. Send 3 in src/pe/order.py followed all1, which no longer showed a peer's wd2 reads to be over. The check raised RaceCondition: core 6's write to got3 against core 0's PE read of wd2. With one edit, send 3 waiting for got2, it passed, which bears this out.

In these runs, send 3 raced when the last arrival ahead of it did not follow its senders' final wd2 reads, and held when that arrival (all1 in the old source, got2 in the passing one) did.

Read before the verdict: src/star/order.py:85-164, src/star/down.py:1-80, src/pe/order.py:1-64, src/star/norm2.py:1-80, src/gmlp/plan.py:1-50, src/pe/enter.py:1-40, src/gmlp/gate.py:34-80, src/pe/attend.py:1-40, src/pe/qkv.py:1-44.
